# Will this change to a Trainium2 kernel pass its check?

The kernel runs 3 model parts in a row (loftr, citri, dsdec) on the 8 cores of one Trainium2 chip. It is written with Tile and Bass and kept as a source tree under src/, which a build step joins into one file. The check builds it, runs it in the instruction-level simulator with the race detector on, and compares the outputs with a reference. The source before the change passes.

## The change

~~~diff
--- a/src/citri/pair.py
+++ b/src/citri/pair.py
@@ -1,9 +1,9 @@
 from src.common import exchange
 from src.common.sections import solo
 HALF = 16
-def norm(k):
-    with solo(k, "pair", k.a.h3[:], k.a.h3p[:]):
-        exchange.to_partner(k, ((k.mark.h3, 1),), k.a.h3p[:], k.a.h3[:], k.pair.h3, k.pair.credit)
+def norm(k, more, *tensors):
+    with solo(k, "pair", k.a.h3[:], k.a.h3p[:], *tensors):
+        exchange.to_partner(k, ((k.mark.h3, 1),), k.a.h3p[:], k.a.h3[:], k.pair.h3, k.pair.credit, more)
         k.nc.gpsimd.nop().then_inc(k.mark.pair, 1)
     k.tc.no_sync_barrier()
 def parts(k, n):
--- a/src/common/exchange.py
+++ b/src/common/exchange.py
@@ -9,7 +9,7 @@
             cc.wait_inc(recv, inc, acquire=[dst])
         return cc.last_trigger
 GATHER = dict(repeat="R p f -> S p R f")
-def to_partner(k, ready, dst, src, there, credit=None):
+def to_partner(k, ready, dst, src, there, credit=None, more=None):
     pool = k.nc.gpsimd
     for arm in pool.switch_core_id(n=CHIP_ARMS):
         other = target(arm, arm.logical % 8 ^ 1)
@@ -19,4 +19,6 @@
         pool.remote_dma(dst, src, remote_sem=there, local_sem=k.sent.pair, **other)
         if credit:
             pool.remote_sem_update(remote_sem=credit, local_sem=k.sent.pair, **other)
+        if more:
+            more(arm)
 
--- a/src/common/kernel.py
+++ b/src/common/kernel.py
@@ -7,7 +7,7 @@
 RING = 8
 SMALL = "gains taps citri dsdec edge x0 x1 loftr keys values issued latent bdown"
 SECTIONS = "state dense pair gate attend project mlp final"
-MARKS = "state gate kvs qs mixs os hid3 pair y0 rows0 y0r y1r h3 parts rows1 y1 out0 out1 out2 out3"
+MARKS = "state gate kvs qs mixs os hid3 pair y0 y0r y1r h3 parts rows1 y1 out0 out1 out2 out3"
 ROWS = "y0 y1 fs"
 class Kernel:
     def __init__(self, tc, ins, outs):
--- a/src/common/rows.py
+++ b/src/common/rows.py
@@ -1,20 +1,23 @@
 from concourse import mybir
 from src.common.cores import CHIP_ARMS, arrivals, engines, target
-def keep(k, places, own):
+def keep(k, places, own, ready=()):
+    for sem, value in ready:
+        k.nc.sync.wait_ge(sem, value)
     for dst, src in places[0]:
         k.nc.sync.dma_start(out=dst, in_=src).then_inc(own, 16)
+def arm_sends(k, arm, places, far, sent, ready=()):
+    pool, rank = k.nc.gpsimd, arm.logical % 8
+    if rank:
+        for sem, value in ready:
+            pool.wait_ge(sem, value)
+        for dst, src in places[rank]:
+            pool.remote_dma(dst, src, remote_sem=far, local_sem=sent, **target(arm, 0))
+        pool.nop().then_inc(far, arrivals(len(places[rank])))
 def send(k, places, far, sent, ready=(), ends=()):
-    pool = k.nc.gpsimd
-    for arm in pool.switch_core_id(n=CHIP_ARMS):
-        rank = arm.logical % 8
-        if rank:
-            for sem, value in ready:
-                pool.wait_ge(sem, value)
-            for dst, src in places[rank]:
-                pool.remote_dma(dst, src, remote_sem=far, local_sem=sent, **target(arm, 0))
-            pool.nop().then_inc(far, arrivals(len(places[rank])))
-            for sem, count in ends:
-                pool.wait_ge(sem, engines(arm) * count)
+    for arm in k.nc.gpsimd.switch_core_id(n=CHIP_ARMS):
+        arm_sends(k, arm, places, far, sent, ready)
+        for sem, count in ends if arm.logical % 8 else ():
+            k.nc.gpsimd.wait_ge(sem, engines(arm) * count)
 def landed(k, every, far, count, own, mark):
     sp = k.nc.sync
     sp.clobber_nop([sp.lower_ap(every[:, :])])
--- a/src/schedule.py
+++ b/src/schedule.py
@@ -44,7 +44,7 @@
     return wait, lambda n: cache.copied(k, n, b, (bank,), before[0], alone=True)
 def second(k, n):
     a = k.a
-    with section(k, "dense", "0123", plan1.DENSE + plan2.DENSE, ("h3", 1, "h3 wuk", "4567"), ("y0r", 3, "y0r")):
+    with section(k, "dense", "0123", plan1.DENSE + plan2.DENSE, ("h3", 1, "wuk", "4567"), ("y0r", 3, "y0r h3")):
         stream.behind(k, 1)
         n = vectors.columns(k, n)
         n = mlp.bias(k, n)
@@ -79,7 +79,7 @@
     k.tc.no_sync_barrier()
     return n, [u.act - 3 + b for b in range(4)]
 def half(k, n, free):
-    with section(k, "pair", "0123", plan2.PAIR, ("gate", 3, "e2s hid2 wup wgate", "4567")):
+    with section(k, "pair", "0123", plan2.PAIR, ("gate", 3, "e2s hid2 wup wgate psend", "4567")):
         stream.behind(k, 2)
         load3.latent(k)
         n = vectors.pad(k, n, k.a.wgate)
@@ -97,7 +97,7 @@
     return n
 def third(k, n):
     a = k.a
-    with section(k, "gate", "01234567", plan3.GATE, ("kvs", 1, "kvs"), ("qs", 2, "qs"), ("y1r", 1, "y1r")):
+    with section(k, "gate", "01234567", plan3.GATE, ("kvs", 1, "kvs"), ("qs", 2, "qs y1r")):
         stream.behind(k, 3)
         stream.run(k, plan3.WUV, load3.third(k))
         n = down.own(k, n, range(6))
@@ -150,11 +150,7 @@
     state.gather(k)
     stream.release(k)
     n, free = second(k, n)
-    with solo(k, "rows0", k.y0[:, :], a.y0r[:]):
-        rows.send(k, out.places(k, k.y0), k.far.y0, k.sent.y0)
-        k.nc.gpsimd.nop().then_inc(k.mark.rows0, 1)
-    k.tc.no_sync_barrier()
-    pair.norm(k)
+    pair.norm(k, lambda arm: rows.arm_sends(k, arm, out.places(k, k.y0), k.far.y0, k.sent.y0), k.y0[:, :], a.y0r[:])
     stream.release(k)
     n = half(k, n, free)
     gate.gather(k)
@@ -165,7 +161,7 @@
     (n,) = got
     stream.release(k)
     with solo(k, "rows1", k.y1[:, :], a.y1r[:]):
-        rows.send(k, out2.places(k, k.y1), k.far.y1, k.sent.y1)
+        rows.send(k, out2.places(k, k.y1), k.far.y1, k.sent.y1, ((k.mark.y1r, 1),))
         k.nc.gpsimd.nop().then_inc(k.mark.rows1, 1)
     k.tc.no_sync_barrier()
     with solo(k, "y0", k.y0[:, :], a.y0r[:]):
@@ -174,7 +170,7 @@
     rows.store(k, k.y0[:, :], k.outs[0][:, :])
     n = fourth(k, n)
     with solo(k, "y1", k.y1[:, :], a.y1r[:]):
-        rows.keep(k, out2.places(k, k.y1), k.own.y1)
+        rows.keep(k, out2.places(k, k.y1), k.own.y1, ((k.mark.y1r, 1),))
         rows.landed(k, k.y1, k.far.y1, 2, (k.own.y1, 32), k.mark.y1)
     sent = oproj3.gather_mix(k)
     rows.store(k, k.y1[0:512, :], k.outs[1][0:512, :], sent)
~~~

## Review

The diff replaces the rows0 section and the mark rows0 in src/schedule.py, and moves the wait on y1r out of section "gate" into rows.send and rows.keep. This look reads lines 1 to 80 of src/schedule.py: how does second declare its waits, and what does it emit for y0r and h3?

~~~text
$ cat -n src/schedule.py | sed -n '1,80p'
1	from src.citri import conv, down, gate, pair, up
2	from src.citri import load as load2
3	from src.citri import norm as norm2
4	from src.citri import out as out2
5	from src.citri import plan as plan2
6	from src.common import consts, rows, stream
7	from src.common.kernel import START
8	from src.common.sections import close, section, solo
9	from src.dsdec import cache, context, final, latent, scores, vectors, weights
10	from src.dsdec import down as down3
11	from src.dsdec import load as load3
12	from src.dsdec import mlp as mlp3
13	from src.dsdec import oproj as oproj3
14	from src.dsdec import plan as plan3
15	from src.dsdec import query as query3
16	from src.loftr import kv, load, mlp, norm, oproj, out, query, state
17	from src.loftr import plan as plan1
18	def first(k):
19	    with section(k, "state", "01234567", plan1.STATE, ("state", 4, "ssend")):
20	        load.start(k)
21	        n = consts.fixed(k, START)
22	        k.nc.tensor.wait_ge(k.dve, 1)
23	        consts.warm(k, 3, 60)
24	        n, ready = norm.run(k, n)
25	        n = p = kv.project(k, n, ready)
26	        consts.warm(k, 5, 12)
27	        n = kv.counts(k, n)
28	        n = kv.activate(k, n, p.pe)
29	        n = kv.state(k, n, k.mark.state)
30	        n = query.project(k, n)
31	        n = cache.latents(k, n, 0, ((2, 3, 0), (6, 7, 0)))
32	        n = load2.taps(k, n)
33	        n = load2.columns(k, n)
34	        n = load.columns(k, n)
35	        n = consts.means(k, n)
36	        n = state.blank(k, n)
37	        close(k, n, "state")
38	    return n
39	def between(k, b, bank):
40	    before = []
41	    def wait(n):
42	        before.append(n.pe)
43	        return cache.turned(k, n, b, (bank,))
44	    return wait, lambda n: cache.copied(k, n, b, (bank,), before[0], alone=True)
45	def second(k, n):
46	    a = k.a
47	    with section(k, "dense", "0123", plan1.DENSE + plan2.DENSE, ("h3", 1, "h3 wuk", "4567"), ("y0r", 3, "y0r")):
48	        stream.behind(k, 1)
49	        n = vectors.columns(k, n)
50	        n = mlp.bias(k, n)
51	        n = norm2.bias(k, n)
52	        n = conv.diagonals(k, n, range(8))
53	        n = down.begin(k, n)
54	        stream.run(k, plan3.LAT[2], [load3.cache(k, 2)])
55	        stream.run(k, plan1.WO, load.weights(k, "w_o"))
56	        stream.run(k, plan3.LAT[3], [*(load3.cache(k, b) for b in range(3, 6)), load3.keys(k)])
57	        n = cache.latents(k, n, 2, ((1, 6, 0),))
58	        consts.warm(k, 5, 16)
59	        n = state.total(k, n)
60	        n = query.mix(k, n)
61	        n = o = oproj.run(k, n)
62	        n = mlp.norm(k, n, *between(k, 3, (3, 4, 0, 0)))
63	        n = mlp.up(k, n)
64	        n = vectors.turn(k, n)
65	        n = mlp.down(k, n)
66	        stream.run(k, plan1.WMUP, load.weights(k, "w_mup", "w_mdown"))
67	        stream.run(k, plan2.WUP, load2.second(k, o.pe))
68	        down.bias(k)
69	        n, ready = conv.edges(k, n)
70	        n = conv.run(k, n, ready, lambda n: out.copy(k, out.turn(k, n), n.pe + 1, k.mark.y0r))
71	        c = n.pe
72	        n = vectors.blank(k, n)
73	        n = norm2.run(k, n, c, *between(k, 4, (4, 5, 0, 0)))
74	        k.nc.vector.wait_ge(k.dve, n.dve)
75	        k.nc.vector.nop().then_inc(k.mark.h3, 1)
76	        n = u = up.run(k, n, True)
77	        stream.run(k, plan3.WQ, load3.second(k, c))
78	        close(k, n, "dense")
79	    k.tc.no_sync_barrier()
80	    return n, [u.act - 3 + b for b in range(4)]
~~~

Line 47 lists the tiles h3 and wuk with "4567" under h3 at 1, and tile y0r under y0r at 3. The change moves tile h3 under the y0r entry; line 75 increments mark h3 after line 70 passes k.mark.y0r to out.copy. Lines 80 to 159 of src/schedule.py follow: which order of sections and Pool work stands after line 80, and what do these lines hold about y1r?

~~~text
$ cat -n src/schedule.py | sed -n '80,159p'
80	    return n, [u.act - 3 + b for b in range(4)]
81	def half(k, n, free):
82	    with section(k, "pair", "0123", plan2.PAIR, ("gate", 3, "e2s hid2 wup wgate", "4567")):
83	        stream.behind(k, 2)
84	        load3.latent(k)
85	        n = vectors.pad(k, n, k.a.wgate)
86	        n = cache.keys(k, n, 4)
87	        n = cache.latents(k, n, 5, ((6, 7, 0),))
88	        before = n.act
89	        n = up.run(k, n, False, free, down.rows(k, n, before))
90	        n = n._replace(pe=n.pe + 1)
91	        n = gate.sums(k, n, k.mark.gate)
92	        m, act = n, n.act
93	        n = down.partial(k, n, range(1), act)
94	        n = gate.squeeze(k, n, k.mark.gate)
95	        n = down.partial(k, n, range(1, 8), act)
96	        close(k, n, "pair")
97	    return n
98	def third(k, n):
99	    a = k.a
100	    with section(k, "gate", "01234567", plan3.GATE, ("kvs", 1, "kvs"), ("qs", 2, "qs"), ("y1r", 1, "y1r")):
101	        stream.behind(k, 3)
102	        stream.run(k, plan3.WUV, load3.third(k))
103	        n = down.own(k, n, range(6))
104	        n = gate.excite(k, n)
105	        n = w = down.own(k, n, range(6, 8))
106	        n = gate.forward(k, n)
107	        n = f = query3.norm(k, n)
108	        n = h = down.scaled(k, n, w.pe)
109	        n = query3.project(k, n, f, k.mark.kvs)
110	        n = query3.absorb(k, n, k.mark.qs)
111	        k.nc.tensor.wait_ge(k.mark.qs, 2)
112	        n = g = down.gated(k, n, h.act)
113	        n = cache.rotary(k, n, (1, 2, 3))
114	        n = out2.turn(k, n, g.dve, k.mark.y1r)
115	        close(k, n, "gate")
116	    return n
117	def fourth(k, n):
118	    with section(k, "attend", "0123456", plan3.ATTEND, ("mixs", 1, "mixs")):
119	        stream.behind(k, 4)
120	        stream.run(k, plan3.WO, load3.fourth(k))
121	        n = p = scores.pack(k, n)
122	        n = final.blank(k, n)
123	        n = vectors.pad(k, n, k.a.wupg)
124	        k.nc.tensor.wait_ge(k.act, p.act)
125	        k.nc.tensor.wait_ge(k.dve, p.dve)
126	        n = u = scores.past(k, n, 0, range(5))
127	        n = latent.norm(k, n)
128	        n = scores.past(k, n, 1, range(2))
129	        n = m = weights.maximum(k, n._replace(dve=n.dve), 0, u.pe)
130	        n = r = latent.rotary(k, n, m.dve - 3)
131	        n = e = weights.powers(k, n, 0, m.dve)
132	        n = scores.new(k, n, r.dve)
133	        n = v = scores.past(k, n, 1, range(2, 5))
134	        n = q = weights.late(k, n, 0, n.dve)
135	        n = x = weights.maximum(k, n, 1, v.pe)
136	        n = f = weights.factors(k, n, 0, q.act)
137	        n = weights.powers(k, n, 1, x.dve)
138	        n = z = weights.late(k, n, 1, x.dve)
139	        n = weights.turn(k, n, 0, f.dve)
140	        n = g = weights.factors(k, n, 1, z.act)
141	        n = weights.turn(k, n, 1, g.dve)
142	        n = context.context(k, n)
143	        n = context.mix(k, n, k.mark.mixs)
144	        consts.warm(k, 3, 24)
145	        close(k, n, "attend")
146	    return n
147	def run(k):
148	    a = k.a
149	    n = first(k)
150	    state.gather(k)
151	    stream.release(k)
152	    n, free = second(k, n)
153	    with solo(k, "rows0", k.y0[:, :], a.y0r[:]):
154	        rows.send(k, out.places(k, k.y0), k.far.y0, k.sent.y0)
155	        k.nc.gpsimd.nop().then_inc(k.mark.rows0, 1)
156	    k.tc.no_sync_barrier()
157	    pair.norm(k)
158	    stream.release(k)
159	    n = half(k, n, free)
~~~

Lines 81 to 159 show half with one ending on mark gate at 3, third with y1r at 1, and the old Pool order: rows0 send, its barrier, then pair.norm. The print stopped before the rows1 hunk, so its part stays open. This grep, from the names in the diff: where do y0r, y1r, psend, h3p, rows0 and the pair semaphores get incremented, waited on and placed?

~~~text
$ grep -rnE 'y0r|y1r|psend|h3p|rows0|rows1|sent\.pair|mark\.pair|mark\.h3|pair\.credit|"pair"|to_partner' src
src/citri/down.py:46:        nc.scalar.activation(out=a.psend[:, o, :], in_=out, func=AF.Identity, bias=a.vc2[:, at:at + 1]).then_inc(k.act, 1)
src/citri/plan.py:6:    "ident brow pat y0o gb2 h3p psend vc2 wdown wsq ysb wuk wukT wkv lat5 latT5 "
src/citri/up.py:9:    x, j, width = (a.h3, 0, 129) if own else (a.h3p, 1, 128)
src/citri/out.py:8:    nc.scalar.copy(a.y1r[:], a.bf(6)).then_inc(mark, 1)
src/citri/out.py:11:    return [[(every[96 + 116 * r:212 + 116 * r, :], k.a.y1r[0:116, :]), (every[12 * r:12 * r + 12, :], k.a.y1r[116:128, :])] for r in range(8)]
src/citri/pair.py:5:    with solo(k, "pair", k.a.h3[:], k.a.h3p[:]):
src/citri/pair.py:6:        exchange.to_partner(k, ((k.mark.h3, 1),), k.a.h3p[:], k.a.h3[:], k.pair.h3, k.pair.credit)
src/citri/pair.py:7:        k.nc.gpsimd.nop().then_inc(k.mark.pair, 1)
src/citri/pair.py:10:    with solo(k, "parts", k.a.psend[:], k.a.precv[:]):
src/citri/pair.py:11:        exchange.to_partner(k, ((k.pair.credit, HALF), (k.act, n.act)), k.a.precv[:], k.a.psend[:], k.pair.parts)
src/schedule.py:47:    with section(k, "dense", "0123", plan1.DENSE + plan2.DENSE, ("h3", 1, "h3 wuk", "4567"), ("y0r", 3, "y0r")):
src/schedule.py:70:        n = conv.run(k, n, ready, lambda n: out.copy(k, out.turn(k, n), n.pe + 1, k.mark.y0r))
src/schedule.py:75:        k.nc.vector.nop().then_inc(k.mark.h3, 1)
src/schedule.py:82:    with section(k, "pair", "0123", plan2.PAIR, ("gate", 3, "e2s hid2 wup wgate", "4567")):
src/schedule.py:96:        close(k, n, "pair")
src/schedule.py:100:    with section(k, "gate", "01234567", plan3.GATE, ("kvs", 1, "kvs"), ("qs", 2, "qs"), ("y1r", 1, "y1r")):
src/schedule.py:114:        n = out2.turn(k, n, g.dve, k.mark.y1r)
src/schedule.py:153:    with solo(k, "rows0", k.y0[:, :], a.y0r[:]):
src/schedule.py:155:        k.nc.gpsimd.nop().then_inc(k.mark.rows0, 1)
src/schedule.py:167:    with solo(k, "rows1", k.y1[:, :], a.y1r[:]):
src/schedule.py:169:        k.nc.gpsimd.nop().then_inc(k.mark.rows1, 1)
src/schedule.py:171:    with solo(k, "y0", k.y0[:, :], a.y0r[:]):
src/schedule.py:176:    with solo(k, "y1", k.y1[:, :], a.y1r[:]):
src/schedule.py:199:        k.nc.gpsimd.wait_ge(k.sent.pair, 48)
src/common/arena.py:27:KEEP = [("y0c", [128, 4, 182], BF), ("y0o", [128, 4, 128], BF), ("y0r", [128, 2, 512], BF)]
src/common/arena.py:30:    ("h3", [128, 8, 129], BF), ("gb2", [128, 8], F32), ("h3p", [128, 8, 129], BF),
src/common/arena.py:33:    ("y1T", [128, 8, 128], BF), ("y1r", [128, 1024], BF),
src/common/arena.py:42:PSEND = [("psend", [128, 8, 128], BF)]
src/common/arena.py:74:    put("psend", spots["c2"][0], PSEND, 2048)
src/common/exchange.py:12:def to_partner(k, ready, dst, src, there, credit=None):
src/common/exchange.py:19:        pool.remote_dma(dst, src, remote_sem=there, local_sem=k.sent.pair, **other)
src/common/exchange.py:21:            pool.remote_sem_update(remote_sem=credit, local_sem=k.sent.pair, **other)
src/common/kernel.py:10:MARKS = "state gate kvs qs mixs os hid3 pair y0 rows0 y0r y1r h3 parts rows1 y1 out0 out1 out2 out3"
src/common/kernel.py:23:        self.pair = sems("pair", "credit h3 parts", fresh=True)
src/loftr/out.py:13:        k.nc.vector.tensor_copy(k.a.y0r[row:row + m, min(i, 1), :], k.a.bf(bank)[:m, at:at + 512]).then_inc(mark, 1)
src/loftr/out.py:16:    return [[(every[96 + 116 * r:212 + 116 * r, :], k.a.y0r[0:116, 0, :]), (every[12 * r:12 * r + 12, :], k.a.y0r[32:44, 1, :]),
src/loftr/out.py:17:               (every[1024 + 32 * r:1056 + 32 * r, :], k.a.y0r[0:32, 1, :])] for r in range(8)]
~~~

The grep shows y1r marked by one Act copy at src/citri/out.py line 8, y0r by Vector copies at src/loftr/out.py line 13, and psend, the tile put under mark gate, placed by src/common/arena.py line 74. From the names section, solo and close imported at src/schedule.py line 8: which tiles do an ending tuple and solo place under which mark and count, and what does close add?

~~~text
$ cat -n src/common/sections.py | sed -n '1,70p'
1	CLOSERS = 4
2	def section(k, name, banks, names, *ready):
3	    done = {(getattr(k.fin, name), CLOSERS): k.a.pick(names, banks)} | {(getattr(k.mark, m), value): k.a.pick(*what) for m, value, *what in ready}
4	    return k.tc.tile_critical(name=name, done=done)
5	def solo(k, mark, *tensors):
6	    return k.tc.tile_critical(name=mark, done={(getattr(k.mark, mark), 1): list(tensors)})
7	def close(k, n, name):
8	    for engine, sem, count in ((k.nc.tensor, k.pe, n.pe), (k.nc.scalar, k.act, n.act), (k.nc.vector, k.dve, n.dve), (k.nc.gpsimd, k.pool, n.pool)):
9	        engine.wait_ge(sem, count)
10	        engine.nop().then_inc(getattr(k.fin, name), 1)
~~~

The grep shows src/citri/out.py line 8 as the Act copy that marks y1r, and the diff now lets rows.send and rows.keep wait for that mark. This look follows y1r to that function: which banks, which waits and which increments stand in out2.turn before the copy?

~~~text
$ cat -n src/citri/out.py | sed -n '1,20p'
1	def turn(k, n, dve, mark):
2	    nc, a = k.nc, k.a
3	    for b in range(8):
4	        nc.tensor.wait_ge(k.dve, dve - 1 + b // 4)
5	        ins = nc.tensor.transpose(a.bf(6)[:, b * 128:b * 128 + 128], a.y1T[:, b, :], a.ident[:])
6	    ins.then_inc(k.pe, 1)
7	    nc.scalar.wait_ge(k.pe, n.pe + 1)
8	    nc.scalar.copy(a.y1r[:], a.bf(6)).then_inc(mark, 1)
9	    return n._replace(pe=n.pe + 1)
10	def places(k, every):
11	    return [[(every[96 + 116 * r:212 + 116 * r, :], k.a.y1r[0:116, :]), (every[12 * r:12 * r + 12, :], k.a.y1r[116:128, :])] for r in range(8)]
~~~

src/common/sections.py lines 3 and 6 map each mark and count to a list of tiles, with fin at 4 from close. src/citri/out.py line 8 copies bank 6 to y1r with the mark alone and no k.act. Read on in src/schedule.py: what do the lines from 159 on do with rows1, y0 and y1?

~~~text
$ cat -n src/schedule.py | sed -n '159,215p'
159	    n = half(k, n, free)
160	    gate.gather(k)
161	    stream.release(k)
162	    pair.parts(k, n)
163	    got = []
164	    query3.scatter(k, lambda: got.append(third(k, n)))
165	    (n,) = got
166	    stream.release(k)
167	    with solo(k, "rows1", k.y1[:, :], a.y1r[:]):
168	        rows.send(k, out2.places(k, k.y1), k.far.y1, k.sent.y1)
169	        k.nc.gpsimd.nop().then_inc(k.mark.rows1, 1)
170	    k.tc.no_sync_barrier()
171	    with solo(k, "y0", k.y0[:, :], a.y0r[:]):
172	        rows.keep(k, out.places(k, k.y0), k.own.y0)
173	        rows.landed(k, k.y0, k.far.y0, 3, (k.own.y0, 48), k.mark.y0)
174	    rows.store(k, k.y0[:, :], k.outs[0][:, :])
175	    n = fourth(k, n)
176	    with solo(k, "y1", k.y1[:, :], a.y1r[:]):
177	        rows.keep(k, out2.places(k, k.y1), k.own.y1)
178	        rows.landed(k, k.y1, k.far.y1, 2, (k.own.y1, 32), k.mark.y1)
179	    sent = oproj3.gather_mix(k)
180	    rows.store(k, k.y1[0:512, :], k.outs[1][0:512, :], sent)
181	    with section(k, "project", "34", plan3.PROJECT, ("os", 1, "os")):
182	        n = oproj3.oproj(k, n, k.mark.os)
183	        consts.warm(k, 3, 32)
184	        close(k, n, "project")
185	    oproj3.gather_o(k)
186	    stream.release(k)
187	    with section(k, "mlp", "2356", plan3.MLP, ("hid3", 1, "hid3")):
188	        stream.behind(k, 5)
189	        stream.run(k, plan3.WDOWN, load3.sixth(k))
190	        n = mlp3.norm(k, n)
191	        n = mlp3.gate(k, n, k.mark.hid3)
192	        consts.warm(k, 6, 24)
193	        close(k, n, "mlp")
194	    sent = mlp3.gather_hidden(k)
195	    rows.store(k, k.y1[512:1024, :], k.outs[1][512:1024, :], sent)
196	    with section(k, "final", "01234", plan3.FINAL, *((f"out{q}", 1, f"y2r{q}") for q in range(4))):
197	        n = d = down3.down(k, n)
198	        final.send(k, d)
199	        k.nc.gpsimd.wait_ge(k.sent.pair, 48)
200	        consts.warm(k, 1, 30)
201	        n = final.total(k, n)
202	        close(k, n, "final")
203	    for q in range(4):
204	        (k.nc.sync if q % 2 else k.nc.scalar).dma_start(out=k.outs[2][:, q * 512:q * 512 + 512], in_=k.a.y2r[q][:])
~~~

Lines 162 to 180 put pair.parts, then third inside query3.scatter, then rows1, y0, fourth and y1; the diff lists y1r under mark qs at 2. This grep asks for the definition of scatter, of absorb and of pick, and where the marks qs, kvs and gate and tile precv are set, waited on or placed.

~~~text
$ grep -rnE 'def (scatter|absorb|pick|gather|squeeze|sums|partial)\b|precv|mark\.(qs|kvs|gate)|solo\(k|wait_ge\(mark|then_inc\(mark|no_sync_barrier' src
src/citri/down.py:37:def partial(k, n, blocks, act):
src/citri/down.py:64:        nc.vector.scalar_tensor_tensor(a.y1T[:, o, :], a.precv[:, o, :], a.gl[:, 2, o:o + 1], a.y0o[:, o % 4, :], OP.mult, OP.add).then_inc(k.dve, 1)
src/citri/gate.py:8:def sums(k, n, mark):
src/citri/gate.py:12:    nc.gpsimd.tensor_copy(a.e2s[:, X].rearrange("p (b c) -> p b c", b=4), a.y0o[:, :, NEXT]).then_inc(mark, 1)
src/citri/gate.py:16:    nc.vector.tensor_copy(a.e2s[:, ROWS].rearrange("p (b j c) -> p b j c", b=8, j=2), y[:, :, :, 0:6]).then_inc(mark, 1)
src/citri/gate.py:18:def squeeze(k, n, mark):
src/citri/gate.py:25:    nc.vector.tensor_copy(a.e2s[:, SQ:SQ + 1], out).then_inc(mark, 1)
src/citri/gate.py:27:def gather(k):
src/citri/out.py:8:    nc.scalar.copy(a.y1r[:], a.bf(6)).then_inc(mark, 1)
src/citri/pair.py:5:    with solo(k, "pair", k.a.h3[:], k.a.h3p[:]):
src/citri/pair.py:8:    k.tc.no_sync_barrier()
src/citri/pair.py:10:    with solo(k, "parts", k.a.psend[:], k.a.precv[:]):
src/citri/pair.py:11:        exchange.to_partner(k, ((k.pair.credit, HALF), (k.act, n.act)), k.a.precv[:], k.a.psend[:], k.pair.parts)
src/citri/pair.py:13:    k.tc.no_sync_barrier()
src/schedule.py:79:    k.tc.no_sync_barrier()
src/schedule.py:91:        n = gate.sums(k, n, k.mark.gate)
src/schedule.py:94:        n = gate.squeeze(k, n, k.mark.gate)
src/schedule.py:109:        n = query3.project(k, n, f, k.mark.kvs)
src/schedule.py:110:        n = query3.absorb(k, n, k.mark.qs)
src/schedule.py:111:        k.nc.tensor.wait_ge(k.mark.qs, 2)
src/schedule.py:153:    with solo(k, "rows0", k.y0[:, :], a.y0r[:]):
src/schedule.py:156:    k.tc.no_sync_barrier()
src/schedule.py:167:    with solo(k, "rows1", k.y1[:, :], a.y1r[:]):
src/schedule.py:170:    k.tc.no_sync_barrier()
src/schedule.py:171:    with solo(k, "y0", k.y0[:, :], a.y0r[:]):
src/schedule.py:176:    with solo(k, "y1", k.y1[:, :], a.y1r[:]):
src/common/arena.py:31:    ("hid2", [128, 8, 2, 132], BF), ("pat", [128, 14], BF), ("precv", [128, 8, 128], BF), ("yT", [128, 8, 128], BF), ("ysb", [128, 8], BF),
src/common/arena.py:99:    def pick(self, names, banks=""):
src/common/sections.py:5:def solo(k, mark, *tensors):
src/common/stream.py:15:    k.tc.no_sync_barrier()
src/common/stream.py:17:    k.tc.no_sync_barrier()
src/common/rows.py:23:    sp.nop().then_inc(mark, 1)
src/common/rows.py:29:    k.tc.no_sync_barrier()
src/loftr/kv.py:47:        nc.scalar.activation(out=a.ssend[0:64, 2 * h:2 * h + 2, :], in_=p[0:64, :, 0:65], func=AF.Copy).then_inc(mark, 1)
src/loftr/kv.py:49:        nc.vector.tensor_copy(a.ssend[64:128, 2 * h:2 * h + 2, :], p[64:128, :, 64:129]).then_inc(mark, 1)
src/loftr/state.py:8:def gather(k):
src/loftr/out.py:13:        k.nc.vector.tensor_copy(k.a.y0r[row:row + m, min(i, 1), :], k.a.bf(bank)[:m, at:at + 512]).then_inc(mark, 1)
src/dsdec/query.py:41:    nc.scalar.activation(out=a.kvs[:], in_=kv, func=AF.Copy, scale=a.r3c[:, 0:1]).then_inc(mark, 1)
src/dsdec/query.py:43:def absorb(k, n, mark):
src/dsdec/query.py:56:    nc.scalar.copy(qs[:, 0:8], a.f32(5)[:, 0:384].rearrange("p (i s b) -> p i s b", i=8, s=8)).then_inc(mark, 1)
(46 lines in all)
~~~

The grep puts absorb at src/dsdec/query.py line 43 with a qs increment at line 56 and kvs at line 41, gate increments at src/citri/gate.py lines 12, 16 and 25, and precv in src/common/arena.py line 31. This look follows the qs mark: where do both qs increments and scatter stand?

~~~text
$ cat -n src/dsdec/query.py | sed -n '34,90p'
34	    product(k, kv, ((a.xg[:, i, :], a.wkv[:, i, :]) for i in range(16))).then_inc(k.pe, 1)
35	    nc.vector.wait_ge(k.act, factor.act - 2)
36	    for i, (out, src, m) in enumerate(((a.qn, q, 128), (a.qr, r, 64))):
37	        nc.vector.wait_ge(k.pe, n.pe + i + 1)
38	        nc.vector.tensor_tensor(out[:], src.rearrange("p (h t) -> p h t", h=2), spread(a.r3[0:m, :], 1, 2), OP.mult).then_inc(k.dve, 1)
39	    nc.scalar.wait_ge(k.act, factor.act)
40	    nc.scalar.wait_ge(k.pe, n.pe + 3)
41	    nc.scalar.activation(out=a.kvs[:], in_=kv, func=AF.Copy, scale=a.r3c[:, 0:1]).then_inc(mark, 1)
42	    return n._replace(pe=n.pe + 3, dve=n.dve + 2)
43	def absorb(k, n, mark):
44	    nc, a = k.nc, k.a
45	    nc.tensor.wait_ge(k.act, n.act)
46	    nc.tensor.wait_ge(k.dve, n.dve - 1)
47	    for c in range(4):
48	        for h in range(2):
49	            at = (2 * c + h) * 48
50	            ins = nc.tensor.matmul(a.f32(5)[:, at:at + 48], a.wukT[:, h, c * 128:c * 128 + 128], a.qn[:, h, :], start=True, stop=True)
51	    ins.then_inc(k.pe, 1)
52	    nc.tensor.wait_ge(k.dve, n.dve)
53	    nc.tensor.matmul(a.f32(0)[0:64, 0:96], a.turn[:], a.qr[:].rearrange("p h t -> p (h t)"), start=True, stop=True).then_inc(k.pe, 1)
54	    nc.scalar.wait_ge(k.pe, n.pe + 1)
55	    qs = a.qs[:].rearrange("p s i b -> p i s b")
56	    nc.scalar.copy(qs[:, 0:8], a.f32(5)[:, 0:384].rearrange("p (i s b) -> p i s b", i=8, s=8)).then_inc(mark, 1)
57	    nc.vector.wait_ge(k.pe, n.pe + 2)
58	    nc.vector.tensor_copy(qs[0:64, 8:10], a.f32(0)[0:64, 0:96].rearrange("p (i s b) -> p i s b", i=2, s=8)).then_inc(mark, 1)
59	    return n._replace(pe=n.pe + 2)
60	def scatter(k, before):
61	    exchange.broadcast(k.tc, (k.a.kvall[:], k.a.kvs[:], dict(rearrange="R (S b) c -> S b R c")),
62	                       (k.a.qall[:].rearrange("p r i b -> p r (i b)"), k.a.qs[:].rearrange("p s i b -> p (s i b)"), dict(rearrange="R p (S f) -> S p R f")), before=before)
~~~

Both qs increments stand at src/dsdec/query.py lines 56 and 58, on Act and Vector, and none follows in this listing; those lines do not show how broadcast places third. The earlier grep puts pick at src/common/arena.py line 99 and psend at line 74: where do psend, y0r and y1r lie, and which tile shares bytes with psend?

~~~text
$ cat -n src/common/arena.py | sed -n '26,105p'
26	]
27	KEEP = [("y0c", [128, 4, 182], BF), ("y0o", [128, 4, 128], BF), ("y0r", [128, 2, 512], BF)]
28	ACT2 = [
29	    ("ub", [128, 8, 128], BF), ("c2", [128, 8, 128], BF), ("c2q", [128, 8, 128], BF), ("mu2", [128, 128], F32), ("rs3", [128, 128], F32),
30	    ("h3", [128, 8, 129], BF), ("gb2", [128, 8], F32), ("h3p", [128, 8, 129], BF),
31	    ("hid2", [128, 8, 2, 132], BF), ("pat", [128, 14], BF), ("precv", [128, 8, 128], BF), ("yT", [128, 8, 128], BF), ("ysb", [128, 8], BF),
32	    ("e2s", [128, 121], BF), ("e2r", [128, 8, 121], BF), ("sq", [128, 4], F32), ("sqb", [128, 1], BF), ("gl", [128, 3, 8], F32),
33	    ("y1T", [128, 8, 128], BF), ("y1r", [128, 1024], BF),
34	]
35	ACT3 = [
36	    ("x3f", [128, 8, 48], F32), ("x3", [128, 8, 48], BF), ("x3q", [128, 8, 48], BF), ("xg", [128, 16, 48], BF), ("r3", [128, 48], F32), ("r3c", [48, 1], F32),
37	    ("qn", [128, 2, 48], BF), ("qr", [64, 2, 48], BF), ("qs", [128, 8, 10, 6], BF), ("qall", [128, 8, 10, 6], BF), ("qpad", [128, 5, 6, 32], BF),
38	    ("kvs", [48, 72], BF), ("kvall", [6, 8, 72], BF), ("latn", [6, 576], BF), ("lsq", [6, 4], F32), ("krt", [64, 6], BF),
39	    ("newT", [128, 5, 6], BF), ("P", [96, 2, 512], BF), ("smx", [96, 2, 8], F32), ("sown", [96, 2, 3], F32), ("snew", [96, 2], F32), ("dg", [96, 2, 96], BF), ("PT", [128, 2, 4, 96], BF), ("pn", [96, 2, 6], BF), ("PTn", [6, 2, 96], BF), ("ctxT", [128, 4, 96], BF),
40	    ("y2T", [128, 16, 48], BF), *((f"y2r{q}", [48, 512], BF) for q in range(4)), ("rotT", [64, 6, 512], BF),
41	]
42	PSEND = [("psend", [128, 8, 128], BF)]
43	ACT3B = [
44	    ("mixs", [128, 16, 6], BF), ("mixall", [128, 8, 96], BF), ("os", [128, 2, 48], BF), ("oall", [128, 8, 96], BF),
45	    ("xn", [128, 16, 48], F32), ("xnq", [128, 16, 48], BF), ("xg2", [128, 16, 48], BF), ("r4", [128, 48], F32),
46	    ("gt", [128, 3, 48], F32), ("tt", [128, 3, 48], F32), ("ut", [128, 3, 48], F32), ("hid3", [128, 3, 48], BF), ("fs", [128, 96], BF),
47	]
48	W1 = [("wk", [128, 4, 512], BF), ("wv", [128, 4, 512], BF), ("wq", [128, 4, 512], BF), ("wo", [128, 4, 512], BF)]
49	W1B = [("wdown", [128, 8, 1024], BF)]
50	W1C = [("wupg", [128, 16, 384], BF)]
51	W2 = [("wmup", [128, 4, 1024], BF), ("wmdown", [128, 8, 512], BF)]
52	W2B = [("wgate", [128, 16, 384], BF), ("hidall", [128, 8, 144], BF), ("fall", [128, 8, 96], BF)]
53	W3 = [("wup", [128, 8, 1024], BF)]
54	W3B = [(f"wuv{b}", [128, 2048], BF) for b in range(4)]
55	W4 = [(f"latT{b}", [128, 4, 512], BF) for b in range(3)]
56	DIAG = [("diag", [128, 8, 11, 128], BF)]
57	DIAGB = [("wq3", [128, 16, 384], BF), ("wo3", [128, 16, 256], BF)]
58	DIAGC = [("wdown3", [128, 24, 256], BF)]
59	OWN = [*((f"latT{b}", [128, 4, 512], BF) for b in range(3, 6)), ("wsq", [128, 8, 128], BF), ("wex", [128, 1024], BF), *((f"lat{b}", [128, 4, 512], BF) for b in range(6)),
60	       ("rot", [128, 6, 4, 64], BF),
61	       ("wkv", [128, 16, 72], BF), ("wuk", [128, 4, 2, 128], BF), ("wukT", [128, 2, 512], BF)]
62	def plan():
63	    spots, marks = {}, {}
64	    def put(mark, base, items, room=None):
65	        got, end = lay(base, *items)
66	        assert room is None or end <= base + room, (mark, end - base, room)
67	        spots.update(got)
68	        marks[mark] = end
69	        return end
70	    a = put("const", BASE, CONST)
71	    b = max(put("act1", a, ACT1), put("act3", a, ACT3))
72	    c = put("keep", b, KEEP)
73	    d = put("act2", c, ACT2)
74	    put("psend", spots["c2"][0], PSEND, 2048)
75	    put("act3b", c, ACT3B, 12832)
76	    e = put("w1", d, W1)
77	    put("w1b", d, W1B, e - d)
78	    put("w1c", d, W1C, e - d)
79	    f = put("w2", e, W2)
80	    put("w2b", e, W2B, f - e)
81	    h = put("w3", f, W3)
82	    put("w3b", f, W3B, h - f)
83	    f = put("w4", h, W4)
84	    g = put("diag", f, DIAG)
85	    put("diagb", f, DIAGB, g - f)
86	    put("diagc", f, DIAGC, 12288)
87	    put("own", g, OWN)
88	    return spots, marks
89	class Arena:
90	    def __init__(self, nc):
91	        spots, marks = plan()
92	        0 and print({k: v - BASE for k, v in marks.items()}, "room", END - BASE)
93	        self.slab = nc.alloc_sbuf_tensor("slab", [128, (END - BASE) // 2 - 64], BF)
94	        for name, (offset, shape, dtype) in spots.items():
95	            setattr(self, name, nc.alloc_sbuf_tensor_at(name, shape, dtype, offset=offset))
96	        self.lat, self.latT, self.wuv = ([getattr(self, f"{name}{b}") for b in range(count)] for name, count in (("lat", 6), ("latT", 6), ("wuv", 4)))
97	        self.y2r = [getattr(self, f"y2r{q}") for q in range(4)]
98	        self.bank = [nc.alloc_psum_tensor(f"bank{i}", [128, 512], F32) for i in range(BANKS)]
99	    def pick(self, names, banks=""):
100	        return [getattr(self, n)[:] for n in names.split()] + [self.bank[int(b)][:] for b in banks]
101	    def f32(self, i):
102	        return self.bank[i][:]
103	    def bf(self, i):
104	        return self.bank[i][:].bitcast(BF)
~~~

src/common/arena.py line 74 lays psend on c2, and lines 33 and 27 give y1r and y0r places. The earlier grep shows psend still named in src/citri/plan.py line 6, so psend may stand under both fin.pair and mark gate in the dictionary of src/common/sections.py line 3. How does the library treat the done argument of tile_critical, and a tensor named twice?

~~~text
$ grep -rnE '\bdone\b.*(=|:|\bfor\b|\bin\b|assert|raise)|def tile_critical|def no_sync_barrier' lib/concourse
(library or docs, not printed)
~~~

The grep gave the stub of tile_critical at lib/concourse/tile_rust.pyi lines 849 to 854 and no rule yet for a tensor named twice. Reading those lines follows from that: what does done promise, and what of a tensor that stands under two semaphores?

~~~text
$ cat -n lib/concourse/tile_rust.pyi | sed -n '824,903p'
(library or docs, not printed)
~~~

Those stub lines give only the type of done, so the rule for a tensor named twice stays unprinted. From src/citri/pair.py line 11 and src/citri/down.py line 46: does the count n.act cover the psend writes, does to_partner wait for its ready pairs before the send in each arm, and which plan list holds psend?

~~~text
$ grep -rnE 'sem, value|wait_ge\(sem|pool\.wait_ge|act=n\.act|act=act|psend|for o in|for .* in blocks|^PAIR|^DENSE|^GATE|^[A-Z]+ = \($|def partial|def to_partner|remote_dma\(dst|remote_sem_update|pair\.(h3|parts)|mark\.parts|x, j, width' src
src/citri/down.py:18:    out = [a.f32(BANK)[:, o * W:o * W + W] for o in range(8)]
src/citri/down.py:21:        for o in range(8):
src/citri/down.py:37:def partial(k, n, blocks, act):
src/citri/down.py:46:        nc.scalar.activation(out=a.psend[:, o, :], in_=out, func=AF.Identity, bias=a.vc2[:, at:at + 1]).then_inc(k.act, 1)
src/citri/down.py:47:    return n._replace(pe=n.pe + len(blocks), act=n.act + len(blocks))
src/citri/down.py:49:    for o in blocks:
src/citri/down.py:56:    for o in range(8):
src/citri/down.py:59:    return n._replace(act=n.act + 8)
src/citri/down.py:62:    nc.vector.wait_ge(k.pair.parts, HALF)
src/citri/down.py:63:    for o in range(8):
src/citri/norm.py:10:    n = n._replace(act=n.act + 4, dve=n.dve + 2)
src/citri/gate.py:40:    for o in range(8):
src/citri/gate.py:50:    return n._replace(pe=n.pe + 1, act=n.act + 2, dve=n.dve + 5)
src/citri/plan.py:2:DENSE = (
src/citri/plan.py:5:PAIR = (
src/citri/plan.py:6:    "ident brow pat y0o gb2 h3p psend vc2 wdown wsq ysb wuk wukT wkv lat5 latT5 "
src/citri/conv.py:6:    for b in blocks:
src/citri/conv.py:27:        for sem, value in ready[s // 4] if s % 4 == 0 else ():
src/citri/conv.py:28:            nc.tensor.wait_ge(sem, value)
src/citri/up.py:9:    x, j, width = (a.h3, 0, 129) if own else (a.h3p, 1, 128)
src/citri/up.py:11:        nc.tensor.wait_ge(k.pair.h3, HALF)
src/citri/up.py:12:    for o in range(8):
src/citri/up.py:29:    return n._replace(pe=n.pe + 8, act=n.act + 8, dve=n.dve + (8 if own else 0))
src/citri/load.py:20:    return n._replace(act=n.act + 1)
src/citri/pair.py:6:        exchange.to_partner(k, ((k.mark.h3, 1),), k.a.h3p[:], k.a.h3[:], k.pair.h3, k.pair.credit)
src/citri/pair.py:10:    with solo(k, "parts", k.a.psend[:], k.a.precv[:]):
src/citri/pair.py:11:        exchange.to_partner(k, ((k.pair.credit, HALF), (k.act, n.act)), k.a.precv[:], k.a.psend[:], k.pair.parts)
src/citri/pair.py:12:        k.nc.gpsimd.nop().then_inc(k.mark.parts, 1)
src/schedule.py:162:    pair.parts(k, n)
src/common/arena.py:42:PSEND = [("psend", [128, 8, 128], BF)]
src/common/arena.py:74:    put("psend", spots["c2"][0], PSEND, 2048)
src/common/sections.py:9:        engine.wait_ge(sem, count)
src/common/gemm.py:4:        for sem, value in waits:
src/common/gemm.py:5:            k.nc.tensor.wait_ge(sem, value)
src/common/stream.py:7:        for sem, value in credits:
src/common/stream.py:8:            sp.wait_ge(sem, value)
src/common/rows.py:11:            for sem, value in ready:
src/common/rows.py:12:                pool.wait_ge(sem, value)
src/common/rows.py:14:                pool.remote_dma(dst, src, remote_sem=far, local_sem=sent, **target(arm, 0))
src/common/rows.py:17:                pool.wait_ge(sem, engines(arm) * count)
(84 lines in all)
~~~

The last grep shows psend writes incrementing k.act at src/citri/down.py line 46 with the count at line 47, and psend in the PAIR list; it did not print the waits in src/common/exchange.py. Open: the library rule for a tensor under two done entries, and the full body of to_partner.

## Verdict

1. The change joins the y0r sends to the pair section, adds psend to gate at 3, and moves y1r from its mark to qs at 2.
2. y1r: the Act copy at src/citri/out.py line 8 marks y1r. Before, the y1r reads in both solos waited for y1r at 1. Now qs (src/dsdec/query.py lines 56 and 58) may come earlier, but arm_sends waits for y1r before each sending rank's sends and keep waits on sync before its DMA. Rank 0 sends nothing. So y1r is closed.
3. h3 and y0r: y0r at 3 replaces h3 at 1 as the entry wait; pair.py line 6 still passes mark h3 at 1 to to_partner. Neither mark needs the pair section: schedule.py lines 70 and 75 sit in the section before it. The wait inside to_partner was not printed, so this is only likely.
4. psend: each write increments k.act (down.py lines 46 and 47), and pair.py line 11 passes k.act at n.act and the credit. psend lies on c2 (arena.py line 74). So psend is likely closed, on the same unread wait.
5. rows0: y0r is now handed on by mark pair, incremented after the sends; arena.py line 27 gives y0r its own KEEP bytes.
6. Heaviest risk: psend stands in PAIR (plan.py line 6) and under gate, and the library rule for that was not printed. It stays open and is weighed as accepted, likely with a wait for either or both. Answer: passes.

Forecast: passes.

## The check

~~~text
tile_stack_loftr_citri_dsdec.py: 49 modules, 1636 lines
Relative error of output 0 in the simulator: 2.717e-03
Relative error of output 1 in the simulator: 4.004e-03
Relative error of output 2 in the simulator: 4.575e-03
1 passed
~~~

## What the pass rests on

The check passed with relative errors from 2.717e-03 to 4.575e-03, so the doubled psend entry was accepted. The y1r wait in the rows1 hunk looks like the wait that carries most. This look, from line 166 of src/schedule.py, reads stream.release and behind: does any line there give Pool or sync another order after third?

~~~text
$ cat -n src/common/stream.py | sed -n '1,40p'
1	from src.common.kernel import RING
2	def run(k, first, loads):
3	    sp = k.nc.sync
4	    for i, (out, src, credits) in enumerate(loads, first):
5	        if i >= RING:
6	            sp.wait_ge(k.ring[i % RING], 16 * (i // RING))
7	        for sem, value in credits:
8	            sp.wait_ge(sem, value)
9	        sp.dma_start(out=out, in_=src).then_inc(k.ring[i % RING], 16)
10	def landed(k, i):
11	    return k.ring[i % RING], 16 * (i // RING + 1)
12	def wait(engine, k, i):
13	    engine.wait_ge(*landed(k, i))
14	def release(k):
15	    k.tc.no_sync_barrier()
16	    k.nc.gpsimd.nop().then_inc(k.go, 1)
17	    k.tc.no_sync_barrier()
18	def behind(k, i):
19	    k.nc.sync.wait_ge(k.go, i)
~~~

Lines 14 to 19 show release as a Pool nop that increments k.go between two barriers without sync, and behind as the wait of sync on it; neither waits for y1r. The body of src/common/exchange.py was left unread: what do broadcast, which encloses third at src/schedule.py line 164, and to_partner make Pool wait for?

~~~text
$ cat -n src/common/exchange.py | sed -n '1,30p'
1	from src.common.cores import CHIP_ARMS, engines, target
2	EVERY = [list(range(8))]
3	def broadcast(tc, *moves, before=None):
4	    with tc.collective(replica_groups=EVERY, shared_outs=[dst for dst, _, _ in moves], sems=len(moves)) as cc:
5	        if before:
6	            before()
7	        incs = [cc.remote_dma_broadcast_einops(dst, src, remote_sem=recv, **pattern) for (dst, src, pattern), recv in zip(moves, cc.sems)]
8	        for (dst, _, _), recv, inc in zip(moves, cc.sems, incs):
9	            cc.wait_inc(recv, inc, acquire=[dst])
10	        return cc.last_trigger
11	GATHER = dict(repeat="R p f -> S p R f")
12	def to_partner(k, ready, dst, src, there, credit=None, more=None):
13	    pool = k.nc.gpsimd
14	    for arm in pool.switch_core_id(n=CHIP_ARMS):
15	        other = target(arm, arm.logical % 8 ^ 1)
16	        assert engines(arm, arm.logical % 8 ^ 1) == 16
17	        for sem, value in ready:
18	            pool.wait_ge(sem, value)
19	        pool.remote_dma(dst, src, remote_sem=there, local_sem=k.sent.pair, **other)
20	        if credit:
21	            pool.remote_sem_update(remote_sem=credit, local_sem=k.sent.pair, **other)
22	        if more:
23	            more(arm)
~~~

Line 18 waits for each ready pair before the send in an arm, which closes the open part on h3 and psend; broadcast emits third before its sends, and no line of 3 to 10 names y1r. From line 112 of src/schedule.py: what work does down.gated put between qs and the y1r copy, and on which engines?

~~~text
$ cat -n src/citri/down.py | sed -n '49,70p'
49	    for o in blocks:
50	        ins = product(k, k.a.f32(6 + o // 4)[:, o % 4 * 128:o % 4 * 128 + 128], ((block(k.a.wdown, i, o), k.a.hid2[:, i, 0, 0:128]) for i in range(8)))
51	        if o % 4 == 3:
52	            ins.then_inc(k.pe, 1)
53	            n = n._replace(pe=n.pe + 1)
54	    return n
55	def scaled(k, n, pe):
56	    for o in range(8):
57	        k.nc.scalar.wait_ge(k.pe, pe - 1 + o // 4)
58	        k.nc.scalar.mul(k.a.yT[:, o, :], k.a.f32(6 + o // 4)[:, o % 4 * 128:o % 4 * 128 + 128], k.a.gl[:, 2, o:o + 1]).then_inc(k.act, 1)
59	    return n._replace(act=n.act + 8)
60	def gated(k, n, act):
61	    nc, a = k.nc, k.a
62	    nc.vector.wait_ge(k.pair.parts, HALF)
63	    for o in range(8):
64	        nc.vector.scalar_tensor_tensor(a.y1T[:, o, :], a.precv[:, o, :], a.gl[:, 2, o:o + 1], a.y0o[:, o % 4, :], OP.mult, OP.add).then_inc(k.dve, 1)
65	    nc.vector.wait_ge(k.act, act)
66	    for h in range(2):
67	        s = slice(4 * h, 4 * h + 4)
68	        nc.vector.wait_ge(k.dve, n.dve + 4 * h + 4)
69	        nc.vector.tensor_tensor(a.y1T[:, s, :], a.y1T[:, s, :], a.yT[:, s, :], OP.add).then_inc(k.dve, 1)
70	    return n._replace(dve=n.dve + 10)
~~~

Lines 60 to 70 show the y1T sums on Vector, which src/schedule.py line 112 puts after absorb; the transposes and the Act copy into y1r follow in src/citri/out.py lines 3 to 8. None of these lines makes Pool wait. The patch takes away the y1r wait of rows.send in the rows1 section and leaves the one in keep. Does Pool then send y1r before or without order to the Act copy at src/citri/out.py line 8?

The pair (k.mark.y1r, 1) passed to rows.send in section rows1 makes Pool of ranks 1 to 7 wait for the Act copy into y1r. The entry of rows1 now covers y1r at qs 2, and both qs increments stand before Vector's y1T sums, the transposes and that copy. No printed line of broadcast or release names y1r. Without the pair Pool should send y1r rows to rank 0 unordered with the copy: the kernel should fail with a data race on y1r, or with an uninitialized read where the send runs first.

~~~diff
--- a/src/schedule.py
+++ b/src/schedule.py
@@ -161,7 +161,7 @@
     (n,) = got
     stream.release(k)
     with solo(k, "rows1", k.y1[:, :], a.y1r[:]):
-        rows.send(k, out2.places(k, k.y1), k.far.y1, k.sent.y1, ((k.mark.y1r, 1),))
+        rows.send(k, out2.places(k, k.y1), k.far.y1, k.sent.y1)
         k.nc.gpsimd.nop().then_inc(k.mark.rows1, 1)
     k.tc.no_sync_barrier()
     with solo(k, "y0", k.y0[:, :], a.y0r[:]):
~~~

The build should succeed and the run should fail on a core of rank 1 to 7: most likely a RaceCondition between Pool's remote DMA read of y1r and the Act copy, else an uninitialized read of y1r.

~~~text
tile_stack_loftr_citri_dsdec.py: 49 modules, 1636 lines
E   concourse.bass_interp.WorkerRaceCondition: Worker process crashed during simulation: 2 (exit code 1), 3 (exit code 1), 5 (exit code 1), 6 (exit code 1)
E   Worker 2 raised bass_rust.RaceCondition: Single-core race (core 1)
E   READ(timed_kernel/y1r_193) without proper synchronization with prior op WRITE(timed_kernel/y1r_193) which is Activation instruction #109, but this READ is only synchronized with Activation instructions through #107. The current op is SDMA packets on hostgen queue block 1 (after this core's REBASE #1) engines 0,1,2,3,4,5,6,7,8,9,10,11,12,13,14,15 (#13 on engine 0).
E   Prior Instruction I-3554 : ACT TensorCopy wait:S[at_pe]>=93 out=[dt.bfloat16@timed_kernel/y1r_193_set:[[1024, 128], [1, 1024]]] in=[dt.bfloat16@bank6_set:[[1024, 128], [1, 1024]]]  update:S[mark_y1r]++1 layer=timed_kernel
E   Current Instruction I-3594 :  PL RemoteDMAHostgenTriggerAnt out=[dt.bfloat16@y1_every_set+217088:[[1, 1], [1, 118784]]] in=[dt.bfloat16@timed_kernel/y1r_193_set:[[1024, 116], [1, 1024]]] local_sem_update=SyncUpdate(sync_type='semaphore', id=158, ant_name='sent_y1', update_mode='sem-add-imm', update_value=16, update_reg=None) dma_engine_masks=[65535] alu_ops=[0] n_srcs=[1] n_dsts=[1] dst_core_ids=[4] dst_routing_ids=[0] dst_write_sems=[155] dst_write_sem_names=['far_y1'] src_core_ids=[256] src_read_sems=[256] src_read_sem_names=['']  layer=timed_kernel
E   Prior WRITE AP: PhysicalAccessPattern(ap=[[1024, 128], [1, 1024]], offset=0, dtype=dt.bfloat16, dynamic_ap_info=None, memref='timed_kernel/y1r_193', memsetref='timed_kernel/y1r_193_set', shape_register=None, bass_ap=None)
E   Current READ AP: PhysicalAccessPattern(ap=[[1024, 116], [1, 1024]], offset=0, dtype=dt.bfloat16, dynamic_ap_info=None, memref='timed_kernel/y1r_193', memsetref='timed_kernel/y1r_193_set', shape_register=None, bass_ap=None)
E   Shadow view of prior WRITE:1448
E   Shadow view of current READ:1467
E   Prior Instruction Traceback:
E     File "test_sim_stack_loftr_citri_dsdec.py", line 1161, in test_tile_stack_loftr_citri_dsdec
E       _rtest()
E     File "test_sim_stack_loftr_citri_dsdec.py", line 867, in test_tile_stack_loftr_citri_dsdec
E       _ret = tile_stack_loftr_citri_dsdec_kernel(tc, ins, outs)
E     File "src/main.py:9, in tile_stack_loftr_citri_dsdec_kernel
E       schedule__run(common_kernel__Kernel(tc, ins, outs))
E     File "src/schedule.py:160, in schedule__run
E       dsdec_query__scatter(k, lambda: got.append(schedule__third(k, n)))
E     File "src/dsdec/query.py:61, in dsdec_query__scatter
E       common_exchange__broadcast(k.tc, (k.a.kvall[:], k.a.kvs[:], dict(rearrange="R (S b) c -> S b R c")),
E     File "src/common/exchange.py:6, in common_exchange__broadcast
E       before()
E     File "src/schedule.py:160, in <lambda>
E       dsdec_query__scatter(k, lambda: got.append(schedule__third(k, n)))
E     File "src/schedule.py:114, in schedule__third
E       n = citri_out__turn(k, n, g.dve, k.mark.y1r)
E     File "src/citri/out.py:8, in citri_out__turn
E       nc.scalar.copy(a.y1r[:], a.bf(6)).then_inc(mark, 1)
E   Current Instruction Traceback:
E     File "test_sim_stack_loftr_citri_dsdec.py", line 1161, in test_tile_stack_loftr_citri_dsdec
E       _rtest()
E     File "test_sim_stack_loftr_citri_dsdec.py", line 867, in test_tile_stack_loftr_citri_dsdec
E       _ret = tile_stack_loftr_citri_dsdec_kernel(tc, ins, outs)
E     File "src/main.py:9, in tile_stack_loftr_citri_dsdec_kernel
E       schedule__run(common_kernel__Kernel(tc, ins, outs))
E     File "src/schedule.py:164, in schedule__run
E       common_rows__send(k, citri_out__places(k, k.y1), k.far.y1, k.sent.y1)
E     File "src/common/rows.py:18, in common_rows__send
E       common_rows__arm_sends(k, arm, places, far, sent, ready)
E     File "src/common/rows.py:14, in common_rows__arm_sends
E       pool.remote_dma(dst, src, remote_sem=far, local_sem=sent, **common_cores__target(arm, 0))
E   caused by RuntimeError: in instruction I-3594: OpDebugInfo(OpDebugInfoData { op_name: None, tensorizer_id: None, filename: Some("tile_stack_loftr_citri_dsdec.py"), lineno: Some(631), bass_funcname: Some("common_rows__arm_sends"), kernel_name: Some("test_tile_stack_loftr_citri_dsdec:timed_kernel"), 
E   (The other workers' errors are in this exception's `raised`, and on stderr.)
1 failed
~~~

## Why

In src/schedule.py the changed section "gate" lists tile y1r under mark qs at 2, although the Act copy into y1r (src/citri/out.py line 8) is emitted after both qs increments. The change passes (k.mark.y1r, 1) to rows.send in rows1 and to rows.keep in y1. With both waits the kernel passed; without the one in rows.send the run ended in a RaceCondition on core 1: the remote DMA read of y1r was synchronized with Activation instructions through #107, while the copy was #109. The runs do not isolate the wait in rows.keep, the y0r sends moved into pair, or psend under gate. The kernel held with y1r listed under its own mark, and the changed kernel with rows.send waiting for that mark; it failed when that wait was taken from the changed kernel.

Read before the verdict: src/schedule.py:1-80, src/schedule.py:80-159, src/common/sections.py:1-70, src/citri/out.py:1-20, src/schedule.py:159-215, src/dsdec/query.py:34-90, src/common/arena.py:26-105, lib/concourse/tile_rust.pyi:824-903.
